# Will this change to a Trainium2 kernel pass its check?

The kernel runs 3 model parts in a row (fastc, vitl, phimoe) on the 8 cores of one Trainium2 chip. It is written with Tile and Bass and kept as a source tree under src/, which a build step joins into one file. The check builds it, runs it in the instruction-level simulator with the race detector on, and compares the outputs with a reference. The source before the change passes.

## The change

~~~diff
--- a/src/fastc/ffn.py
+++ b/src/fastc/ffn.py
@@ -13,7 +13,7 @@
     _, rstd = norm.feature_norm(k, tag, norm.chunks_of(x), bank, k.tile("mean512"), idle, scaled=(h[:, :, 0:n], f["gain"]), between=ready)
     switch(k, SILU)
     return h, rstd
-def run(k, f, h, rstd, per_bank, down=None):
+def run(k, f, h, rstd, per_bank, second):
     nc, n, tag = k.nc, f["n"], f["tag"]
     hid, z, b = (k.tile(f"{s}_{tag}") for s in ("hid", "z", "b"))
     ups, total = k.columns[f["b_up"]], c.HID // 128
@@ -41,23 +41,26 @@
             act = nc.scalar.activation(hid[:, m + i, :], out[:, i, :], ACT.Silu, bias=bias[:, i : i + 1])
         flags.up("feed_hidden", act)
     tiles, early = [hid, z, b, rstd, ups[0]], [h, *(k.tile(f"{f['up'].name}{i}") for i in range(f["up"].pieces))]
-    if down is None:
-        feed.run(groups, products, empty, [], None, tiles, early)
-        return
-    out, sums = down[0], [k.arena.banks(i) for i in down[1]]
-    xh = k.tile("xh")
-    def step(m, j):
-        mm = nc.tensor.matmul(sums[m][:, 0:n], lhsT=f["down"].at(k, j, m * 128, m * 128 + 128), rhs=hid[:, j, :], start=j == 0, stop=j == total - 1)
-        if j == total - 1:
-            flags.up("feed_summed", mm)
-    def finish():
-        for m in range(c.CH):
-            flags.wait(nc.vector, "feed_summed", m + 1)
-            flags.up("feed_out", nc.vector.scalar_tensor_tensor(out[m][:], sums[m][:, 0:n], 0.5, xh[:, m, :], OP.mult, OP.add))
-    order = [(m, j) for j in range(total - TAIL) for m in range(c.CH)] + [(m, j) for m in range(c.CH) for j in range(total - TAIL, total)]
-    steps = [(j // per_bank + 1, lambda m=m, j=j: step(m, j)) for m, j in order]
-    tiles += [out[-1], xh, *sums, *(k.tile(f"{f['down'].name}{i}") for i in range(f["down"].pieces))]
-    feed.run(groups, products, empty, steps, finish, tiles, early, out[:-1])
+    steps, finish, more, outs = second(feed, lambda j: j // per_bank + 1)
+    feed.run(groups, products, empty, steps, finish, [*tiles, *more], early, outs)
+def down(k, f, out, banks):
+    nc, n, total = k.nc, f["n"], c.HID // 128
+    hid, xh, sums = k.tile(f"hid_{f['tag']}"), k.tile("xh"), [k.arena.banks(i) for i in banks]
+    def stage(feed, need):
+        def step(m, j):
+            lhs = f["down"].at(k, j, m * 128, m * 128 + 128)
+            mm = nc.tensor.matmul(sums[m][:, 0:n], lhsT=lhs, rhs=hid[:, j, :], start=j == 0, stop=j == total - 1)
+            if j == total - 1:
+                feed.f.up("feed_summed", mm)
+        def finish():
+            for m in range(c.CH):
+                feed.f.wait(nc.vector, "feed_summed", m + 1)
+                feed.f.up("feed_out", nc.vector.scalar_tensor_tensor(out[m][:], sums[m][:, 0:n], 0.5, xh[:, m, :], OP.mult, OP.add))
+        order = [(m, j) for j in range(total - TAIL) for m in range(c.CH)] + [(m, j) for m in range(c.CH) for j in range(total - TAIL, total)]
+        steps = [(need(j), lambda m=m, j=j: step(m, j)) for m, j in order]
+        tiles = [out[-1], xh, *sums, *(k.tile(f"{f['down'].name}{i}") for i in range(f["down"].pieces))]
+        return steps, finish, tiles, out[:-1]
+    return stage
 def residual(k, x, f):
     half, xh = k.tile("half_b"), k.tile("xh")
     k.nc.vector.tensor_scalar(half[:], k.cols(f["b_down"], c.CH), 0.5, None, OP.mult)
--- a/src/fastc/leave.py
+++ b/src/fastc/leave.py
@@ -13,16 +13,31 @@
 def residual(k, turned):
     for (part, _, n), ps in zip(PARTS, turned):
         k.nc.vector.scalar_tensor_tensor(k.tile(f"res_{part}")[:], k.tile("b_row")[0:n, :], 0.5, ps[0:n, :], OP.mult, OP.add)
-def finish(k, which, hid, ring):
-    nc = k.nc
-    part, at, n = PARTS[which]
+def first(k, bank):
+    nc, hid, res, ps = k.nc, k.tile("hid_f2"), k.tile("res_b"), k.arena.banks(bank)
+    _, at, n = PARTS[0]
+    def stage(feed, need):
+        def step(j):
+            mm = nc.tensor.matmul(ps[0:n, :], lhsT=hid[:, j, at : at + n], rhs=c.W_F2DOWN.at(k, j, 0, c.D), start=j == 0, stop=j == 15)
+            if j == 15:
+                feed.f.up("feed_summed", mm)
+        def finish():
+            feed.f.wait(nc.vector, "feed_summed", 1)
+            feed.f.up("feed_out", nc.vector.scalar_tensor_tensor(res[:], ps[0:n, :], 0.5, res[:], OP.mult, OP.add))
+        weights = [k.tile(f"{c.W_F2DOWN.name}{i}") for i in range(c.W_F2DOWN.pieces)]
+        return [(need(j), lambda j=j: step(j)) for j in range(16)], finish, [res, ps, *weights], ()
+    return stage
+def second(k, ring):
+    _, at, n = PARTS[1]
+    res, ps = k.tile("res_a"), ring.next()
+    held_rows(k, ps[0:n, :], lambda j: k.tile("hid_f2")[:, j, at : at + n], lambda j: c.W_F2DOWN.at(k, j, 0, c.D), 16)
+    k.nc.vector.scalar_tensor_tensor(res[:], ps[0:n, :], 0.5, res[:], OP.mult, OP.add)
+def norm_out(k, which):
+    part, _, n = PARTS[which]
     res, y0 = k.tile(f"res_{part}"), k.tile(f"y0_{part}")
-    ps = ring.next()
-    held_rows(k, ps[0:n, :], lambda j: hid[:, j, at : at + n], lambda j: c.W_F2DOWN.at(k, j, 0, c.D), 16)
-    nc.vector.scalar_tensor_tensor(res[:], ps[0:n, :], 0.5, res[:], OP.mult, OP.add)
     mean, rstd = norm.row_stats(k, f"r{part}", res[:], k.tile("eps5"))
-    nc.vector.scalar_tensor_tensor(res[:], res[:], mean, k.tile("g_out")[0:n, :], OP.subtract, OP.mult)
-    nc.vector.scalar_tensor_tensor(y0[:], res[:], rstd, k.tile("b_out")[0:n, :], OP.mult, OP.add)
+    k.nc.vector.scalar_tensor_tensor(res[:], res[:], mean, k.tile("g_out")[0:n, :], OP.subtract, OP.mult)
+    k.nc.vector.scalar_tensor_tensor(y0[:], res[:], rstd, k.tile("b_out")[0:n, :], OP.mult, OP.add)
 def send(k):
     gather.rows(k, [(k.tile(f"y0_{p}")[:], k.tile(f"y0_all_{p}")) for p in "ba"])
 def store(k):
--- a/src/schedule.py
+++ b/src/schedule.py
@@ -35,8 +35,7 @@
         bufs = consts.plan("start", "p_out") + f_plan.bufs() + v_plan.bufs() + p_plan.bufs()
         k = Ctx(tc, ins, outs, stack, bufs, STAGES)
         with tc.manual_schedule():
-            fastc(k)
-            vitl(k)
+            vitl(k, fastc(k))
             phimoe(k)
 def fastc(k):
     ar = k.arena
@@ -59,7 +58,7 @@
     h = f_ffn.normed(k, k.tile("x0"), f_config.FFN1, high, lambda: turn(k, "early", high), (0, 4, 0))
     f_ffn.residual(k, k.tile("x0"), f_config.FFN1)
     x1 = [k.tile(f"x1_{m}") for m in range(f_config.CH)]
-    f_ffn.run(k, f_config.FFN1, *h, 2, (x1, [4, 5, 6, 7]))
+    f_ffn.run(k, f_config.FFN1, *h, 2, f_ffn.down(k, f_config.FFN1, x1, [4, 5, 6, 7]))
     k.stream.gate(switch(k, LOGS))
     f_load.qkv_weights(k)
     v_load.first(k)
@@ -94,23 +93,27 @@
     ar.enter("f2")
     turned = f_leave.turn(k, k.tile("x3"), Ring(ar, [6, 7]))
     h = f_ffn.normed(k, k.tile("x3"), f_config.FFN2, Ring(ar, [4, 5]), idle=(0, 3, 6))
-    f_ffn.run(k, f_config.FFN2, *h, 3)
+    f_leave.residual(k, turned)
+    v_fold.column(k)
+    f_ffn.run(k, f_config.FFN2, *h, 3, f_leave.first(k, 5))
     switch(k, LOGS)
-    f_leave.residual(k, turned)
     ar.enter("leave")
     k.exchange.open(k.tile("vx_all"), parts=2)
-    f_leave.finish(k, 0, k.tile("hid_f2"), high)
-    v_fold.biases(k, low)
+    f_leave.norm_out(k, 0)
+    biases = v_fold.biases(k, Ring(ar, [2]))
     warm(k, 8, 3)
-def vitl(k):
+    return biases
+def vitl(k, biases):
     ar = k.arena
     low, high, wide = Ring(ar, [0, 1, 2, 3]), Ring(ar, [4, 5, 6, 7]), Ring(ar, [6, 7])
     ar.enter("v_in")
     switch(k, LOGS)
     v_qkv.spread(k, low)
+    biases()
     v_fold.weights(k, range(3, 4))
     v_qkv.constants(k)
-    f_leave.finish(k, 1, k.tile("hid_f2"), low)
+    f_leave.second(k, low)
+    f_leave.norm_out(k, 1)
     f_leave.send(k)
     v_mix.residual(k)
     warm(k, 8, 3)
--- a/src/vitl/fold.py
+++ b/src/vitl/fold.py
@@ -6,12 +6,13 @@
         nc.gpsimd.tensor_scalar(half[:, 0, :], raw[:, c.IN + j, :], k.col("v_g_a", c.IN + j), None, OP.mult)
         nc.gpsimd.tensor_scalar(half[:, 1, :], raw[:, j, :], k.col("v_g_a", j), None, OP.mult)
         nc.gpsimd.tensor_tensor(out[:, j, :], half[:, 0, :], half[:, 1, :], OP.add)
+def column(k):
+    k.nc.vector.tensor_copy(k.tile("vb_col")[:], k.cols("v_b_a", c.CH))
 def biases(k, ring):
     nc, raw, b = k.nc, k.tile("vw_raw"), k.tile("vb_col")
-    nc.vector.tensor_copy(b[:], k.cols("v_b_a", c.CH))
     ps = ring.next()
     for i in range(3):
         for j in range(c.CH):
             nc.tensor.matmul(ps[:, i : i + 1], lhsT=raw[:, j, i * 128 : i * 128 + 128], rhs=b[:, j : j + 1], start=j == 0, stop=j == c.CH - 1)
-    nc.vector.tensor_tensor(k.tile("vb_qkv")[:], ps[:, 0:3], k.cols("v_b_q", 3), OP.add)
+    return lambda: nc.vector.tensor_tensor(k.tile("vb_qkv")[:], ps[:, 0:3], k.cols("v_b_q", 3), OP.add)
 
--- a/src/vitl/plan.py
+++ b/src/vitl/plan.py
@@ -7,8 +7,8 @@
         Buf("vw_raw", [P, c.CH, 384], BF16, "f1", "v_in"),
         Buf("vw_half", [P, 2, 384], F32, "attn", "v_in"),
         Buf("vw_qkv", [P, c.IN, 384], BF16, "attn", "v_attn"),
-        Buf("vb_col", [P, c.CH], BF16, "leave", "leave"),
-        Buf("vb_qkv", [P, 3], F32, "leave", "v_attn"),
+        Buf("vb_col", [P, c.CH], BF16, "f2", "leave"),
+        Buf("vb_qkv", [P, 3], F32, "v_in", "v_attn"),
         Buf("vx_n", [P, c.HALF], BF16, "v_in", "v_in"),
         Buf("vx_own", [P, c.IN, c.OWN], BF16, "v_in", "v_in"),
         Buf("vx_all", [P, 8, c.IN, c.OWN], BF16, "leave", "v_attn"),
~~~

## Review

The diff moves the PARTS[0] share of the second feed-forward block's down product into the feed, moves the first stage of vb_qkv to v_in, and uses bank 5 in f2 and bank 2 in leave. From the schedule hunks: which stages, banks and calls surround f2 and leave in src/schedule.py?

~~~text
$ cat -n src/schedule.py | sed -n '28,107p'
28	from src.vitl import mix as v_mix
29	from src.vitl import mlp as v_mlp
30	from src.vitl import plan as v_plan
31	from src.vitl import qkv as v_qkv
32	STAGES = ["start", "f1", "qkv", "attn", "mix", "conv", "f2", "leave", "v_in", "v_attn", "v_mix", "v_up", "v_down", "v_leave", "p_in", "p_attn", "p_out"]
33	def run(tc, ins, outs):
34	    with ExitStack() as stack:
35	        bufs = consts.plan("start", "p_out") + f_plan.bufs() + v_plan.bufs() + p_plan.bufs()
36	        k = Ctx(tc, ins, outs, stack, bufs, STAGES)
37	        with tc.manual_schedule():
38	            fastc(k)
39	            vitl(k)
40	            phimoe(k)
41	def fastc(k):
42	    ar = k.arena
43	    low, high, one = Ring(ar, [0, 1, 2, 3]), Ring(ar, [4, 5, 6, 7]), Ring(ar, [7])
44	    f_load.first_weights(k)
45	    pid = f_load.window(k)
46	    started = switch(k, LOGS)
47	    f_load.vectors(k, "early", f_config.EARLY, k.nc.sync)
48	    f_rope.load(k, pid)
49	    f_conv.edges(k, pid)
50	    consts.make(k)
51	    f_load.turn_window(k, low)
52	    k.stream.gate(started)
53	    f_load.second_weights(k)
54	    f_load.early_weights(k)
55	    ar.enter("f1")
56	    f_qkv.constants(k)
57	    k.exchange.open(*f_qkv.landing(k))
58	    f_rope.copies(k)
59	    h = f_ffn.normed(k, k.tile("x0"), f_config.FFN1, high, lambda: turn(k, "early", high), (0, 4, 0))
60	    f_ffn.residual(k, k.tile("x0"), f_config.FFN1)
61	    x1 = [k.tile(f"x1_{m}") for m in range(f_config.CH)]
62	    f_ffn.run(k, f_config.FFN1, *h, 2, (x1, [4, 5, 6, 7]))
63	    k.stream.gate(switch(k, LOGS))
64	    f_load.qkv_weights(k)
65	    v_load.first(k)
66	    f_load.vectors(k, "late", f_config.LATE, k.nc.sync)
67	    v_load.vectors(k)
68	    f_load.rows(k)
69	    f_qkv.weights(k)
70	    ar.enter("qkv")
71	    f_rope.turn(k, low)
72	    f_qkv.normed(k, x1, high)
73	    f_qkv.project(k, low, high)
74	    f_qkv.send(k)
75	    turn(k, "late", low)
76	    turn(k, "vitl", low)
77	    warm(k, 4, 3)
78	    ar.enter("attn")
79	    k.stream.gate(f_qkv.place(k))
80	    f_load.late_weights(k)
81	    k.exchange.open(k.tile("mix_got"))
82	    f_conv.diagonals(k)
83	    v_fold.weights(k, range(3))
84	    f_attend.run(k)
85	    ar.enter("mix")
86	    f_mix.send(k)
87	    f_mix.pair(k)
88	    f_mix.project(k, x1, k.tile("x2"), low)
89	    ar.enter("conv")
90	    f_conv.gated(k, k.tile("x2"), high, low)
91	    v_load.second(k)
92	    out = f_conv.taps(k, low)
93	    f_conv.project(k, out, k.tile("x2"), k.tile("x3"), Ring(ar, [4, 5]), high)
94	    ar.enter("f2")
95	    turned = f_leave.turn(k, k.tile("x3"), Ring(ar, [6, 7]))
96	    h = f_ffn.normed(k, k.tile("x3"), f_config.FFN2, Ring(ar, [4, 5]), idle=(0, 3, 6))
97	    f_ffn.run(k, f_config.FFN2, *h, 3)
98	    switch(k, LOGS)
99	    f_leave.residual(k, turned)
100	    ar.enter("leave")
101	    k.exchange.open(k.tile("vx_all"), parts=2)
102	    f_leave.finish(k, 0, k.tile("hid_f2"), high)
103	    v_fold.biases(k, low)
104	    warm(k, 8, 3)
105	def vitl(k):
106	    ar = k.arena
107	    low, high, wide = Ring(ar, [0, 1, 2, 3]), Ring(ar, [4, 5, 6, 7]), Ring(ar, [6, 7])
~~~

The read showed the stage order and that turn uses Ring [6, 7] and normed uses Ring [4, 5] in stage f2, before run with per_bank 3. Next, from the hunk of src/fastc/ffn.py: how does run fill banks and set the groups, the empty waits, and flags, and what does per_bank 3 mean?

~~~text
$ cat -n src/fastc/ffn.py | sed -n '1,75p'
1	from src.common import norm
2	from src.common.feed import Feed
3	from src.common.tables import SILU, switch
4	from src.common.types import ACT, OP
5	from src.fastc import config as c
6	TAIL = 4
7	def normed(k, x, f, bank, between=lambda: None, idle=(0, 4, 6)):
8	    nc, n, tag = k.nc, f["n"], f["tag"]
9	    h = k.tile(f"h_{tag}")
10	    def ready():
11	        between()
12	        nc.vector.tensor_copy(h[:, :, n : n + 1].rearrange("p c o -> p (c o)"), k.cols(f["bias"], c.CH))
13	    _, rstd = norm.feature_norm(k, tag, norm.chunks_of(x), bank, k.tile("mean512"), idle, scaled=(h[:, :, 0:n], f["gain"]), between=ready)
14	    switch(k, SILU)
15	    return h, rstd
16	def run(k, f, h, rstd, per_bank, down=None):
17	    nc, n, tag = k.nc, f["n"], f["tag"]
18	    hid, z, b = (k.tile(f"{s}_{tag}") for s in ("hid", "z", "b"))
19	    ups, total = k.columns[f["b_up"]], c.HID // 128
20	    feed = Feed(k, f"feed_{tag}", [0, 1, 2, 3])
21	    flags = feed.f
22	    span = lambda g: (g * per_bank, min(per_bank, total - g * per_bank))
23	    groups = -(-total // per_bank)
24	    def products(g, bank):
25	        m, count = span(g)
26	        for i in range(count):
27	            for j in range(c.CH):
28	                at = slice(i * (n + 1), (i + 1) * (n + 1))
29	                mm = nc.tensor.matmul(bank[:, at], lhsT=f["up"].at(k, j, (m + i) * 128, (m + i) * 128 + 128), rhs=h[:, j, :], start=j == 0, stop=j == c.CH - 1)
30	        return mm
31	    def empty(g, bank):
32	        m, count = span(g)
33	        ps = bank[:, 0 : count * (n + 1)].rearrange("p (m t) -> p m t", t=n + 1)
34	        bias, out = b[:, m : m + count], z[:, g % 2, 0:count, :]
35	        feed.made(nc.vector, g)
36	        flags.wait(nc.vector, "feed_hidden", g - 1)
37	        nc.vector.tensor_tensor(bias, ps[:, :, n : n + 1].rearrange("p m o -> p (m o)"), ups[0][:, ups[1] + m : ups[1] + m + count], OP.add)
38	        flags.up("feed_read", nc.vector.tensor_tensor(out, ps[:, :, 0:n], rstd[:].unsqueeze(1).to_broadcast([128, count, n]), OP.mult))
39	        flags.wait(nc.scalar, "feed_read", g + 1)
40	        for i in range(count):
41	            act = nc.scalar.activation(hid[:, m + i, :], out[:, i, :], ACT.Silu, bias=bias[:, i : i + 1])
42	        flags.up("feed_hidden", act)
43	    tiles, early = [hid, z, b, rstd, ups[0]], [h, *(k.tile(f"{f['up'].name}{i}") for i in range(f["up"].pieces))]
44	    if down is None:
45	        feed.run(groups, products, empty, [], None, tiles, early)
46	        return
47	    out, sums = down[0], [k.arena.banks(i) for i in down[1]]
48	    xh = k.tile("xh")
49	    def step(m, j):
50	        mm = nc.tensor.matmul(sums[m][:, 0:n], lhsT=f["down"].at(k, j, m * 128, m * 128 + 128), rhs=hid[:, j, :], start=j == 0, stop=j == total - 1)
51	        if j == total - 1:
52	            flags.up("feed_summed", mm)
53	    def finish():
54	        for m in range(c.CH):
55	            flags.wait(nc.vector, "feed_summed", m + 1)
56	            flags.up("feed_out", nc.vector.scalar_tensor_tensor(out[m][:], sums[m][:, 0:n], 0.5, xh[:, m, :], OP.mult, OP.add))
57	    order = [(m, j) for j in range(total - TAIL) for m in range(c.CH)] + [(m, j) for m in range(c.CH) for j in range(total - TAIL, total)]
58	    steps = [(j // per_bank + 1, lambda m=m, j=j: step(m, j)) for m, j in order]
59	    tiles += [out[-1], xh, *sums, *(k.tile(f"{f['down'].name}{i}") for i in range(f["down"].pieces))]
60	    feed.run(groups, products, empty, steps, finish, tiles, early, out[:-1])
61	def residual(k, x, f):
62	    half, xh = k.tile("half_b"), k.tile("xh")
63	    k.nc.vector.tensor_scalar(half[:], k.cols(f["b_down"], c.CH), 0.5, None, OP.mult)
64	    for m in range(c.CH):
65	        k.nc.vector.tensor_scalar(xh[:, m, :], x[:, m, :], half[:, m : m + 1], None, OP.add)
~~~

The read showed groups of at most per_bank columns: steps carry need j // per_bank + 1, activation raises feed_hidden once per group, finish raises feed_out. The import at line 2 names src/common/feed.py. How does Feed.run order steps against the needs and cover the tiles and outs it is given, and what does it wait for when finish is given?

~~~text
$ cat -n src/common/feed.py | sed -n '1,80p'
1	NAMES = ["feed_" + n for n in ("made", "read", "hidden", "summed", "out")]
2	class Feed:
3	    def __init__(self, k, name, banks, frees="feed_read"):
4	        self.frees = frees
5	        self.k, self.name, self.f, self.banks = k, name, k.flags, [k.arena.banks(b) for b in banks]
6	    def run(self, groups, products, empty, steps, finish, tiles, early, outs=()):
7	        nc, f, done = self.k.nc, self.f, {}
8	        f.enter(NAMES)
9	        with self.k.tc.tile_critical(name=self.name, done=done):
10	            for g in range(groups):
11	                bank = self.banks[g % len(self.banks)]
12	                f.wait(nc.tensor, self.frees, g - len(self.banks) + 1)
13	                f.up("feed_made", products(g, bank))
14	                empty(g, bank)
15	            for need, emit in steps:
16	                f.wait(nc.tensor, "feed_hidden", need)
17	                emit()
18	            if finish:
19	                finish()
20	            f.close(done, {"feed_out" if finish else "feed_hidden": [*tiles, *self.banks], "feed_made": early})
21	            for i, tile in enumerate(outs):
22	                done[(f.sems["feed_out"], i + 1)] = [tile[:]]
23	    def made(self, engine, g):
24	        self.f.wait(engine, "feed_made", g + 1)
~~~

Feed.run issues every group first, then the steps, each waiting for feed_hidden, then finish; when finish is given, close maps feed_out to the tiles and the four banks. The hunk of src/schedule.py calls biases() only after v_qkv.spread(k, low), so bank 2 may be rewritten in between. Which banks does spread in src/vitl/qkv.py (named by the import at schedule line 31) take from low?

~~~text
$ cat -n src/vitl/qkv.py | sed -n '1,50p'
1	from src.common import norm
2	from src.common.types import ACT, BF16, OP
3	from src.vitl import config as c
4	def constants(k):
5	    nc = k.nc
6	    nc.gpsimd.memset(k.tile("v_ext2")[:, :, :, c.HEAD : c.HEAD + 1], 1.0)
7	    for h in range(2):
8	        nc.gpsimd.memset(k.tile(f"v_q{h}")[c.HEAD :, :], 0.0)
9	        nc.gpsimd.memset(k.tile(f"v_k{h}")[c.HEAD :, :], 0.0)
10	        nc.gpsimd.memset(k.tile(f"v_k{h}")[c.HEAD : c.HEAD + 1, :], 1.0)
11	def spread(k, ring):
12	    nc, xn, own, al = k.nc, k.tile("vx_n"), k.tile("vx_own"), k.tile("vx_all")
13	    y0 = k.tile("y0_b")
14	    norm.row_apply(k, xn[:], y0[:], norm.row_stats(k, "v0", y0[:], k.tile("eps5")))
15	    ps = ring.next(BF16)
16	    for j in range(c.IN):
17	        nc.tensor.transpose(ps[:, j * 128 : j * 128 + 128], xn[:, j * 128 : j * 128 + 128], k.tile("eye")[:])
18	    nc.vector.tensor_copy(own[:].rearrange("p c t -> p (c t)"), ps[:, 0:512])
19	    for at in (slice(0, 2), slice(2, 4)):
20	        k.exchange.send([(al[:, :, at, :], own[:, at, :])], acquire=[al[:, :, at, :]], repeat="R p c t -> S p R c t")
21	def project(k, ring):
22	    nc, al, w = k.nc, k.tile("vx_all"), k.tile("vw_qkv")
23	    bias = k.tile("vb_qkv")
24	    jobs = [(half, i, name, ring.next()) for half in range(2) for i, name in enumerate("qk")]
25	    for part in (range(0, 2), range(2, c.IN)):
26	        for half, i, name, ps in jobs:
27	            for j in part:
28	                out = ps[:].rearrange("p (r t) -> p r t", t=c.OWN)
29	                mm = nc.tensor.matmul(out, lhsT=w[:, j, i * 128 : i * 128 + 128], rhs=al[:, half * 4 : half * 4 + 4, j, :], start=j == 0, stop=j == c.IN - 1)
30	    k.stream.gate(mm)
31	    for half, i, name, ps in jobs:
32	        tokens = slice(half * 512, half * 512 + 512)
33	        nc.scalar.activation(k.tile(f"v_{name}0")[0 : c.HEAD, tokens], ps[0 : c.HEAD, :], ACT.Identity, bias=bias[0 : c.HEAD, i : i + 1])
34	        nc.vector.tensor_scalar(k.tile(f"v_{name}1")[0 : c.HEAD, tokens], ps[c.HEAD :, :], bias[c.HEAD :, i : i + 1], None, OP.add)
35	def values(k):
36	    nc, al, w, v = k.nc, k.tile("vx_all"), k.tile("vw_qkv"), k.tile("v_ext2")
37	    def make(bank, half):
38	        for r in range(4):
39	            for j in range(c.IN):
40	                mm = nc.tensor.matmul(bank[:, r * 128 : r * 128 + 128], lhsT=al[:, half * 4 + r, j, :], rhs=w[:, j, 256:], start=j == 0, stop=j == c.IN - 1)
41	        return mm
42	    def put(bank, half):
43	        return nc.scalar.copy(v[:, half * 4 : half * 4 + 4, :, 0 : c.HEAD], bank[:].rearrange("p (r h d) -> p r h d", r=4, h=2))
44	    return [(lambda bank, half=half: make(bank, half), lambda bank, half=half: put(bank, half)) for half in range(2)]
~~~

The diff calls Ring(ar, [2]), ring.next(), k.arena.banks and ar.enter, and Buf stages move in src/vitl/plan.py. How does the arena (file likely src/common/arena.py, since Feed uses k.arena) place buffers by stage, hand out banks, and act at enter?

~~~text
$ cat -n src/common/arena.py | sed -n '1,80p'
1	from typing import NamedTuple
2	from src.common.types import F32, P, PSUM, width_of
3	SBUF_BYTES = 206 * 1024
4	BANK_BYTES = 2048
5	BANKS = 8
6	class Buf(NamedTuple):
7	    name: str
8	    shape: list
9	    dtype: object
10	    first: str
11	    last: str
12	    @property
13	    def nbytes(self):
14	        cells = 1
15	        for n in self.shape[1:]:
16	            cells *= n
17	        return -(-cells * width_of(self.dtype) // 32) * 32
18	def weight_bufs(w, first, last, dtype):
19	    each = lambda s, i: s if isinstance(s, str) else s[i]
20	    return [Buf(f"{w.name}{i}", w.shape(), dtype, each(first, i), each(last, i)) for i in range(w.pieces)]
21	def layout(bufs, stages):
22	    at = {s: i for i, s in enumerate(stages)}
23	    placed, where = [], {}
24	    order = sorted(bufs, key=lambda b: -b.nbytes * (1 + at[b.last] - at[b.first]))
25	    for b in order:
26	        lo, hi = at[b.first], at[b.last]
27	        assert lo <= hi, b
28	        busy = sorted((o, o + n) for o, n, f, l in placed if f <= hi and lo <= l)
29	        off = 0
30	        for start, end in busy:
31	            if off + b.nbytes <= start:
32	                break
33	            off = max(off, end)
34	        assert off + b.nbytes <= SBUF_BYTES, f"no room for {b.name}: {off} + {b.nbytes}"
35	        assert b.name not in where, b.name
36	        placed.append((off, b.nbytes, lo, hi))
37	        where[b.name] = off
38	    return where
39	class Arena:
40	    def __init__(self, tc, stack, bufs, stages):
41	        self.bufs = {b.name: b for b in bufs}
42	        self.where = layout(bufs, stages)
43	        self.sbuf = stack.enter_context(tc.tile_pool(name="arena", bufs=1))
44	        self.psum = stack.enter_context(tc.tile_pool(name="banks", bufs=1, space=PSUM))
45	        self.live, self.order, self.now = {}, list(stages), 0
46	    def enter(self, stage):
47	        assert self.order.index(stage) >= self.now, stage
48	        self.now = self.order.index(stage)
49	    def tile(self, name):
50	        b = self.bufs[name]
51	        span = self.order.index(b.first), self.order.index(b.last)
52	        assert span[0] <= self.now <= span[1], f"{name} used in stage {self.order[self.now]}, planned {b.first} to {b.last}"
53	        if name not in self.live:
54	            self.live[name] = self.sbuf.tile(b.shape, b.dtype, name=name, tag=name, offset=self.where[name])
55	        return self.live[name]
56	    def banks(self, first, count=1, dtype=F32):
57	        cols = count * BANK_BYTES // width_of(dtype)
58	        tag = f"bank{first}x{count}{dtype}"
59	        return self.psum.tile([P, cols], dtype, name=tag.replace(".", "_"), tag=tag, offset=first * BANK_BYTES)
60	class Ring:
61	    def __init__(self, arena, firsts, width=1):
62	        self.arena, self.firsts, self.width, self.turn = arena, list(firsts), width, 0
63	    def next(self, dtype=F32):
64	        first = self.firsts[self.turn % len(self.firsts)]
65	        self.turn += 1
66	        return self.arena.banks(first, self.width, dtype)
~~~

Spread takes one bank, bank 0 of the fresh low ring, so bank 2 is untouched by it; Arena.tile asserts a stage range and banks makes a new pool tile. Hazards named: W_F2DOWN, res_b, b_row or hid_f2 outside their stages or loaded too late for f2; feed counts; banks 2 and 5. Where are these names planned and loaded?

~~~text
$ grep -rnE 'F2DOWN|res_|hid_f2|hid_\{|"hid|vb_col|vb_qkv|b_row|PARTS|y0_|def (warm|held_rows)|def (late_weights|rows)' src
src/vitl/mix.py:9:    res, y0 = k.tile("v_res"), k.tile("y0_b")
src/vitl/plan.py:10:        Buf("vb_col", [P, c.CH], BF16, "leave", "leave"),
src/vitl/plan.py:11:        Buf("vb_qkv", [P, 3], F32, "leave", "v_attn"),
src/vitl/fold.py:10:    nc, raw, b = k.nc, k.tile("vw_raw"), k.tile("vb_col")
src/vitl/fold.py:16:    nc.vector.tensor_tensor(k.tile("vb_qkv")[:], ps[:, 0:3], k.cols("v_b_q", 3), OP.add)
src/vitl/attend.py:5:    v, mix, bias = k.tile("v_ext2"), k.tile("v_mix"), k.tile("vb_qkv")
src/vitl/qkv.py:13:    y0 = k.tile("y0_b")
src/vitl/qkv.py:23:    bias = k.tile("vb_qkv")
src/schedule.py:102:    f_leave.finish(k, 0, k.tile("hid_f2"), high)
src/schedule.py:113:    f_leave.finish(k, 1, k.tile("hid_f2"), low)
src/common/warm.py:1:def warm(k, count, bank):
src/common/feed.py:1:NAMES = ["feed_" + n for n in ("made", "read", "hidden", "summed", "out")]
src/common/project.py:6:def held_rows(k, out, x, w, chunks):
src/common/gather.py:2:def rows(k, pairs):
src/fastc/config.py:22:W_F2DOWN = Weight("w_f2down", "fastc_w_f2down", HID, D, "rows", 4)
src/fastc/config.py:24:FFN2 = dict(tag="f2", gain="g_f2", bias="b_f2", up=W_F2UP, b_up="b_f2up", down=W_F2DOWN, n=OUT)
src/fastc/plan.py:19:        Buf("hid_f1", [P, c.HID // P, c.WIN], BF16, "f1", "f1"),
src/fastc/plan.py:47:        Buf("hid_f2", [P, c.HID // P, c.OUT], BF16, "f2", "v_in"),
src/fastc/plan.py:50:        Buf("b_row", [P, c.D], BF16, "f1", "leave"),
src/fastc/plan.py:53:        Buf("res_b", [P, c.D], F32, "f2", "leave"),
src/fastc/plan.py:54:        Buf("res_a", [c.A, c.D], F32, "f2", "v_in"),
src/fastc/plan.py:55:        Buf("y0_b", [P, c.D], BF16, "leave", "v_mix"),
src/fastc/plan.py:56:        Buf("y0_a", [c.A, c.D], BF16, "leave", "v_mix"),
src/fastc/plan.py:57:        Buf("y0_all_b", [P, 8, c.D], BF16, "leave", "v_mix"),
src/fastc/plan.py:58:        Buf("y0_all_a", [c.A, 8, c.D], BF16, "leave", "v_mix"),
src/fastc/plan.py:60:    for w, last in ((c.W_F1UP, "f1"), (c.W_F1DOWN, "f1"), (c.W_Q, "qkv"), (c.W_K, "qkv"), (c.W_V, "qkv"), (c.W_O, "mix"), (c.W_PW1, "conv"), (c.W_PW2, "conv"), (c.W_F2UP, "f2"), (c.W_F2DOWN, "v_in")):
src/fastc/leave.py:5:PARTS = (("b", c.B0, c.B), ("a", 0, c.A))
src/fastc/leave.py:8:    for _, at, n in PARTS:
src/fastc/leave.py:14:    for (part, _, n), ps in zip(PARTS, turned):
src/fastc/leave.py:15:        k.nc.vector.scalar_tensor_tensor(k.tile(f"res_{part}")[:], k.tile("b_row")[0:n, :], 0.5, ps[0:n, :], OP.mult, OP.add)
src/fastc/leave.py:18:    part, at, n = PARTS[which]
src/fastc/leave.py:19:    res, y0 = k.tile(f"res_{part}"), k.tile(f"y0_{part}")
src/fastc/leave.py:21:    held_rows(k, ps[0:n, :], lambda j: hid[:, j, at : at + n], lambda j: c.W_F2DOWN.at(k, j, 0, c.D), 16)
src/fastc/leave.py:27:    gather.rows(k, [(k.tile(f"y0_{p}")[:], k.tile(f"y0_all_{p}")) for p in "ba"])
src/fastc/leave.py:30:    gather.store(k, out[0 : c.FIRST_B, :], k.tile("y0_all_a")[:])
src/fastc/leave.py:31:    gather.store(k, out[c.FIRST_B :, :], k.tile("y0_all_b")[:])
src/fastc/ffn.py:18:    hid, z, b = (k.tile(f"{s}_{tag}") for s in ("hid", "z", "b"))
src/fastc/load.py:18:def rows(k):
src/fastc/load.py:19:    for tile, name in (("b_row", "b_f2down"), ("g_out", "g_out"), ("b_out", "b_out")):
src/fastc/load.py:30:def late_weights(k):
(43 lines in all)
~~~

Plans: hid_f2, res_a and W_F2DOWN last to v_in, res_b f2 to leave, b_row f1 to leave; PARTS[0] is part b, matching res_b; vb_qkv and vb_col have no reader outside planned stages. Feed counts remain open: from Feed's f.enter, f.up, f.wait and f.close, where are these and warm, held_rows, switch and gate defined?

~~~text
$ grep -rnE 'sem_clear|clear|tile_critical|def (enter|up|wait|close|gate|open|switch|warm|held_rows|row_stats|feature_norm)|Feed\(|feed_' src
src/vitl/mlp.py:12:    feed = Feed(k, "mlp", [0, 1, 2, 3], frees="feed_hidden")
src/vitl/mlp.py:27:        f.up("feed_hidden", act)
src/vitl/mlp.py:31:            f.up("feed_summed", mm)
src/vitl/mlp.py:34:            f.wait(nc.vector, "feed_summed", i + 1)
src/vitl/mlp.py:35:            f.up("feed_out", nc.vector.scalar_tensor_tensor(y1[i][:], sums[i][:], 1.0 / c.GATE, res[:, at], OP.mult, OP.add))
src/common/flags.py:4:    def enter(self, names):
src/common/flags.py:9:    def up(self, name, inst):
src/common/flags.py:13:    def wait(self, engine, name, count):
src/common/flags.py:18:    def close(self, done, finished):
src/common/norm.py:11:def feature_norm(k, tag, x, bank, mean, idle=(0, 4, 6), idle_bank=3, scaled=None, between=lambda: None):
src/common/norm.py:66:def row_stats(k, tag, x, eps):
src/common/warm.py:1:def warm(k, count, bank):
src/common/arena.py:46:    def enter(self, stage):
src/common/feed.py:1:NAMES = ["feed_" + n for n in ("made", "read", "hidden", "summed", "out")]
src/common/feed.py:3:    def __init__(self, k, name, banks, frees="feed_read"):
src/common/feed.py:9:        with self.k.tc.tile_critical(name=self.name, done=done):
src/common/feed.py:13:                f.up("feed_made", products(g, bank))
src/common/feed.py:16:                f.wait(nc.tensor, "feed_hidden", need)
src/common/feed.py:20:            f.close(done, {"feed_out" if finish else "feed_hidden": [*tiles, *self.banks], "feed_made": early})
src/common/feed.py:22:                done[(f.sems["feed_out"], i + 1)] = [tile[:]]
src/common/feed.py:24:        self.f.wait(engine, "feed_made", g + 1)
src/common/stream.py:9:    def gate(self, inst):
src/common/stream.py:16:        with self.tc.tile_critical(name=f"load_{tiles[0].tensor.name if hasattr(tiles[0], 'tensor') else self.turn}", done=done) as section:
src/common/tables.py:3:def switch(k, name):
src/common/project.py:6:def held_rows(k, out, x, w, chunks):
src/common/attention.py:37:        with self.k.tc.tile_critical(name="attention", done=done):
src/common/exchange.py:6:    def open(self, *landing, parts=1):
src/fastc/conv.py:18:def gated(k, x, bank, ring):
src/fastc/ffn.py:20:    feed = Feed(k, f"feed_{tag}", [0, 1, 2, 3])
src/fastc/ffn.py:36:        flags.wait(nc.vector, "feed_hidden", g - 1)
src/fastc/ffn.py:38:        flags.up("feed_read", nc.vector.tensor_tensor(out, ps[:, :, 0:n], rstd[:].unsqueeze(1).to_broadcast([128, count, n]), OP.mult))
src/fastc/ffn.py:39:        flags.wait(nc.scalar, "feed_read", g + 1)
src/fastc/ffn.py:42:        flags.up("feed_hidden", act)
src/fastc/ffn.py:52:            flags.up("feed_summed", mm)
src/fastc/ffn.py:55:            flags.wait(nc.vector, "feed_summed", m + 1)
src/fastc/ffn.py:56:            flags.up("feed_out", nc.vector.scalar_tensor_tensor(out[m][:], sums[m][:, 0:n], 0.5, xh[:, m, :], OP.mult, OP.add))
~~~

Three Feed users share the five feed_ names: FFN1, FFN2 and vitl/mlp.py line 12; FFN2 formerly raised neither feed_summed nor feed_out. The grep placed enter, up, wait and close in src/common/flags.py, lines 4 to 18. Does enter give each Feed fresh semaphores, and on which final counts does close release tiles?

~~~text
$ cat -n src/common/flags.py | sed -n '1,40p'
1	class Flags:
2	    def __init__(self, tc):
3	        self.tc, self.sems, self.counts, self.seen = tc, {}, {}, {}
4	    def enter(self, names):
5	        for name in names:
6	            if name not in self.sems:
7	                self.sems[name] = self.tc.alloc_semaphore(name)
8	        self.counts, self.seen = dict.fromkeys(names, 0), {}
9	    def up(self, name, inst):
10	        inst.then_inc(self.sems[name], 1)
11	        self.counts[name] += 1
12	        return self.counts[name]
13	    def wait(self, engine, name, count):
14	        key = (engine.engine, name)
15	        if count > self.seen.get(key, 0):
16	            engine.wait_ge(self.sems[name], count)
17	            self.seen[key] = count
18	    def close(self, done, finished):
19	        for name, count in self.counts.items():
20	            if count:
21	                done[(self.sems[name], count)] = [t[:] for t in finished.get(name, ())]
~~~

The lines show that enter keeps the semaphores already allocated, zeroes the Python counts and empties seen; close lists each raised semaphore with its count in done. These lines reset no semaphore between FFN1, FFN2 and the mlp; src/common/feed.py line 9 passes done to tile_critical. Where in the library is done handled?

~~~text
$ grep -rnE 'def tile_critical|\bdone\b.*(sem|dict|wait|clear)|critical.*(clear|done|sem|release|entry|acquire)' lib/concourse
(library or docs, not printed)
~~~

The grep pointed to lib/concourse/tile_rust.pyi, where tile_critical is declared at line 849 with the done parameter at line 854. How does that declaration say a section waits on entry, when a tile is released through done, and when the semaphores go back to zero?

~~~text
$ cat -n lib/concourse/tile_rust.pyi | sed -n '846,925p'
(library or docs, not printed)
~~~

The stub gave only the signature of tile_critical, so entry, release and reset of semaphores stay unanswered. Two PSUM hazards from the hunks need both sides: does feature_norm keep rstd, which is read throughout the feed, in PSUM bank 5 that first(k, 5) claims, and does warm or row_stats claim bank 2 before biases() reads it?

~~~text
$ grep -rnE 'banks\(|\.next\(|rstd|idle|warm\(|bn_|PSUM|matmul\(' src/common
src/common/params.py:24:    ps = bank.next(BF16)
src/common/norm.py:4:from src.common.types import ACT, BF16, F32, OP, P, PSUM
src/common/norm.py:9:        Buf(f"{tag}_rstd", [P, n], F32, first, last),
src/common/norm.py:11:def feature_norm(k, tag, x, bank, mean, idle=(0, 4, 6), idle_bank=3, scaled=None, between=lambda: None):
src/common/norm.py:13:    xb, cen, rstd = (k.tile(f"{tag}_{s}") for s in ("xb", "cen", "rstd"))
src/common/norm.py:15:    warm(k, idle[0], idle_bank)
src/common/norm.py:16:    ps = bank.next()
src/common/norm.py:21:        nc.tensor.matmul(ps[:, 0:n], lhsT=mean[:], rhs=rhs, start=c == 0, stop=c == chunks - 1)
src/common/norm.py:23:    if x[0].space == PSUM:
src/common/norm.py:24:        nc.scalar.copy(rstd[:], means)
src/common/norm.py:25:        means = rstd[:]
src/common/norm.py:35:    warm(k, idle[1], idle_bank)
src/common/norm.py:36:    ps = bank.next()
src/common/norm.py:38:        nc.tensor.matmul(ps[:, 0:n], lhsT=mean[:], rhs=xb[:, c, :], start=c == 0, stop=c == chunks - 1)
src/common/norm.py:40:        warm(k, idle[2], idle_bank)
src/common/norm.py:41:    nc.scalar.activation(rstd[:], ps[:, 0:n], ACT.Ln, bias=k.tile("eps5")[:])
src/common/norm.py:42:    nc.scalar.activation(rstd[:], rstd[:], ACT.Exp, scale=-0.5)
src/common/norm.py:43:    return cen, rstd
src/common/norm.py:46:def apply_features(k, cen, rstd, out, gain, bias):
src/common/norm.py:49:        nc.vector.tensor_tensor(out[:, c, :], cen[:, c, :], rstd, OP.mult)
src/common/norm.py:59:    ps = ring.next()
src/common/norm.py:62:            nc.tensor.matmul(ps[:, m : m + 1], lhsT=w.at(k, c, m * 128, m * 128 + 128), rhs=b[:, c : c + 1], start=c == 0, stop=c == w.chunks - 1)
src/common/norm.py:69:        k.nc.vector.bn_stats(k.tile(f"{tag}_st")[0:rows, i, :], x[:, i * 512 : (i + 1) * 512])
src/common/norm.py:73:    nc.vector.bn_aggr(mv[0:rows, 0:2], st[0:rows, 0:pieces, :])
src/common/norm.py:74:    mean, var, rstd = (mv[0:rows, i : i + 1] for i in range(3))
src/common/norm.py:76:    nc.scalar.activation(rstd, var, ACT.Ln, bias=eps[0:rows, :])
src/common/norm.py:77:    nc.scalar.activation(rstd, rstd, ACT.Exp, scale=-0.5)
src/common/norm.py:78:    return mean, rstd
src/common/warm.py:1:def warm(k, count, bank):
src/common/warm.py:2:    zero, ps = k.tile("zero"), k.arena.banks(bank)
src/common/warm.py:4:        k.nc.tensor.matmul(ps[:], lhsT=zero[:, 0:128], rhs=zero[:], start=True, stop=True)
src/common/arena.py:2:from src.common.types import F32, P, PSUM, width_of
src/common/arena.py:44:        self.psum = stack.enter_context(tc.tile_pool(name="banks", bufs=1, space=PSUM))
src/common/arena.py:56:    def banks(self, first, count=1, dtype=F32):
src/common/arena.py:66:        return self.arena.banks(first, self.width, dtype)
src/common/feed.py:5:        self.k, self.name, self.f, self.banks = k, name, k.flags, [k.arena.banks(b) for b in banks]
src/common/project.py:5:    return [k.nc.tensor.matmul(out, lhsT=lhs(c), rhs=x(c), start=c == 0, stop=c == chunks - 1) for c in range(chunks)][0]
src/common/project.py:7:    return [k.nc.tensor.matmul(out, lhsT=x(c), rhs=w(c), start=c == 0, stop=c == chunks - 1) for c in range(chunks)][0]
src/common/attention.py:16:        self.slots = [k.arena.banks(b, 1) for b in range(4)] if many else [k.arena.banks(b, 2) for b in (0, 2)]
src/common/attention.py:17:        self.t_ring, self.o, self.r = [k.arena.banks(b) for b in (4, 5)], k.arena.banks(6), k.arena.banks(7)
(45 lines in all)
~~~

The lines close both banks: rstd is an SBUF Buf (norm.py 9), bank 5's statistics are last read at norm.py 41, warm takes the bank it is given, and row_stats shows no PSUM use. Still open from Feed's done map: do the docs say when a critical section starts, releases tiles listed under done, and resets reused semaphores?

~~~text
$ grep -rnE 'done=|`done`|tile_critical.*(wait|clear|reset|semaphore|zero)|critical section.*(wait|clear|reset|semaphore|zero|start)|listed (in|under)' docs
(library or docs, not printed)
~~~

The docs grep pointed to 02-tile.md: values under done count from the section's entry, so Feeds may share a semaphore, and a tile listed under several keys is finished once all of them are reached. The listing did not spell out entry waits per tile. Open: the unseen load lines of W_F2DOWN, the stage of the v_b columns, and placement after the two Buf changes.

## Verdict

1. The change moves part b's down product into the FFN2 Feed on bank 5, runs residual first, and delays the bias addition to v_in, with its sums in bank 2.
2. Before, Tile ordered finish(0) and biases. Now step j waits for feed_hidden j // 3 + 1, the count raised by the group holding column j (ffn.py 41-42). Finish waits for feed_summed 1, then raises feed_out. Flags.close, called in Feed.run, lists hid, z, b, rstd, ups[0], res_b, bank 5, the W_F2DOWN pieces and the feed banks under feed_out.
3. Shared counts: Flags.enter reuses semaphores, but the docs say values under done count from the section's entry. Closed.
4. Bank 5: its statistics are read at norm.py 41; rstd is SBUF (norm.py 9). Closed.
5. Bank 2 weighs most, being held across spread. The fresh low ring gives spread bank 0 (qkv.py 15, arena.py 63-66); warm takes bank 3; row_stats shows no PSUM use. second follows biases() and gets bank 1. Closed.
6. Stages: res_b f2-leave, res_a and hid_f2 f2-v_in, b_row f1-leave; vb_qkv's readers are in qkv.project and attend. PARTS[0] is b, as hard-coded. Closed for tile planning.
7. Open, with small weight: W_F2DOWN's load lines, likely emitted before f2; the v_b columns' stages; placement of two 32-byte buffers; entry waits per tile.
8. Likely outcome: the same values and a pass.

Forecast: passes.

## The check

~~~text
tile_stack_fastc_vitl_phimoe.py: 44 modules, 1719 lines
Relative error of output 0 in the simulator: 3.855e-03
Relative error of output 1 in the simulator: 4.753e-03
Relative error of output 2 in the simulator: 5.989e-03
1 passed
~~~

## What the pass rests on

The check printed 1 passed, which the forecast named. The choice weighed most was bank 2 for the bias sums, held in PSUM across spread, which takes bank 0 of the low ring. If the sums stood in bank 0, what do the docs say of a pool tile placed by offset over a live tile?

~~~text
$ grep -rnE 'offset=|waiting for tile slot|tile slot|deadlock.*(tile|slot|release)|release.*(same tag|overlap|next tile|slot)|overlap' docs/trainium-docs/programming-models/02-tile.md
(library or docs, not printed)
~~~

The docs answer (02-tile.md, Tile offsets): Tile holds back the first write to a tile placed by offset until the last use of every tile that was written before it on the same bytes. In bank 0 the bias sums would have their last use in biases(), traced after spread. Does moving the sums there, and nothing else, make spread's transposes and copy wait on that later addition?

Bank 2 keeps the bias sums, read by biases() only after v_qkv.spread, apart from bank 0, which spread takes from the fresh low ring. With the sums in bank 0, the transposes of spread must wait for the last use of the sums, the vector addition in biases(). That addition stands behind spread's vector tensor_copy of the transposes, qkv.py line 18. The copy waits for the transposes, the transposes for the addition, and the addition for the copy, so the build should find a cycle.

~~~diff
--- a/src/schedule.py
+++ b/src/schedule.py
@@ -100,7 +100,7 @@
     ar.enter("leave")
     k.exchange.open(k.tile("vx_all"), parts=2)
     f_leave.norm_out(k, 0)
-    biases = v_fold.biases(k, Ring(ar, [2]))
+    biases = v_fold.biases(k, Ring(ar, [0]))
     warm(k, 8, 3)
     return biases
 def vitl(k, biases):
~~~

Likely a deadlock at the build: Tile's scheduler should report a tile slot of bank 0 awaited for ever, and the simulator should never run.

~~~text
tile_stack_fastc_vitl_phimoe.py: 44 modules, 1719 lines
E   concourse.bass_interp.DeadlockException: Deadlock detected!
E   Tile vw_down0_2102 (needed by I-3922, InstRemoteWaitInc from src/common/stream.py:16) is waiting for a slot of tag 'vw_down0' (without tag= or offset=, a tile's tag is its name) of pool 'arena' (bufs=1); live tiles on the bytes of that tag's free slots: w_f2down1_848, w_f2down2_853.
E   Tile bank0x1dt_bfloat16_2001 (needed by I-2002, InstMatmult from src/vitl/qkv.py:17) is waiting for a slot of tag 'bank0x1dt.bfloat16' of pool 'banks' (bufs=1); live tiles on the bytes of that tag's free slots: bank0x1dt_float32_1958.
E   If tiles on the same bytes must be live at the same time, give one of them other bytes, for example with offset= or a larger ring window.
Core 0 deadlocked waiting for tile slot vw_down0_2102 (space=SB, bytes=1048576, tag=Some("vw_down0_arena_95")) in I-3922
Core 0 deadlocked waiting for tile slot bank0x1dt_bfloat16_2001 (space=PSUM, bytes=262144, tag=Some("bank0x1dt.bfloat16_banks_98")) in I-2002
(cores stuck: [0]; every core's waits and its program are in check.log)
1 failed
~~~

## Why

The changed kernel passes with the bias sums in bank 2, although biases() in src/schedule.py reads them only after v_qkv.spread, whose tile is bank 0 of a fresh low ring. When only the sums' bank changed to 0, Tile's scheduler reported a deadlock at the build: the bfloat16 bank 0 tile, needed by the matmul at src/vitl/qkv.py:17, waited for a slot on the bytes of a live float32 bank 0 tile. The sums' last use, the vector addition, is traced behind the copy at qkv.py:18, which reads those matmuls' output. The feed's part is not isolated: neither run varied it. In these runs and the earlier source, the bias sums held where their addition preceded spread or their bank differed from spread's, and failed where they shared bank 0 with the addition behind spread's copy.

Read before the verdict: src/schedule.py:28-107, src/fastc/ffn.py:1-75, src/common/feed.py:1-80, src/vitl/qkv.py:1-50, src/common/arena.py:1-80, src/common/flags.py:1-40, lib/concourse/tile_rust.pyi:846-925.
